# Will this change to a Trainium2 kernel pass its check?

The kernel runs 3 model parts in a row (gemma1b, dsv2, olmo1) on the 8 cores of one Trainium2 chip. It is written with Tile and Bass and kept as a source tree under src/, which a build step joins into one file. The check builds it, runs it in the instruction-level simulator with the race detector on, and compares the outputs with a reference. The source before the change passes.

## The change

~~~diff
--- a/src/common/finished.py
+++ b/src/common/finished.py
@@ -12,6 +12,6 @@
             lane.eng.nop().then_inc(self.sem, 1)
     def done(self):
         k = self.k
-        rest = [k.sb[n][:] for n in sorted(k.sb.used)] + [b[:] for b in k.banks.f32]
+        rest = [k.sb[n][:] for n in sorted(k.sb.used)] + [b[:] for b in k.banks.f32] + [k.y0_own[:]]
         return {(sem, 1): [k.rows[n][:]] for n, sem in self.landed.items()} | {(self.sem, len(self.lanes)): rest}
 
--- a/src/main.py
+++ b/src/main.py
@@ -26,7 +26,8 @@
     with tc.tile_critical(name="all", done=done):
         schedule.run(k)
         done.update(k.finished.done())
-    nc.sync.dma_start(out=outs[0].rearrange("(g r i) d -> r g i d", g=3, r=8), in_=rows["y0"].rearrange("r (g i) d -> r g i d", g=3))
+    for g in range(3):
+        nc.sync.dma_start(out=outs[0][128 * g : 128 * g + 128, :].rearrange("(r i) d -> r i d", r=8), in_=rows["y0"][:, 16 * g : 16 * g + 16, :])
     for out, name in ((outs[1][0:128, :], "y1_0"), (outs[2][:, :], "y2")):
         nc.sync.dma_start(out=out, in_=rows[name].rearrange("p r c -> p (r c)"))
     halves = outs[1][128:256, :].rearrange("p (r i c) -> p i r c", r=8, i=2)
--- a/src/phases/dsv2.py
+++ b/src/phases/dsv2.py
@@ -69,6 +69,7 @@
     second_half(k)
     stream_for_mlp(k, 2)
     finish.turn_rows(k, 1, (2, 3))
+    finish.turn_rows(k, 2, (0, 1))
     o_project.prepare(k)
     mlp.zero_rows(k)
 
--- a/src/phases/last.py
+++ b/src/phases/last.py
@@ -24,52 +24,51 @@
     down(0, 0, 1, 2, 3, banks=(5, 6, 7, 5))
     out.send(k, 1, 4)
     k.m["kT free"] = k.m["up done", 2]
-    for chunk, after in ((0, [k.m["d_y", 0, 0].ready, k.m["query", 1, 1]]), (1, ())):
-        inputs.load_keys(k, chunk, after)
-    for j in range(6):
-        up(1, j)
+    inputs.load_projection(k, 0, k.m["down 1", 2])
+    inputs.load_keys(k, 0, k.m["query", 1, 1])
+    inputs.load_keys(k, 1, k.m["d_y", 0, 0])
+    up(1, 0), up(1, 1), up(1, 2)
+    turn_keys(k, (4, 5), 0, 1)
+    up(1, 3)
     mlp.finish(k, 0, 6)
     project.send(k)
-    for i in range(3):
-        inputs.load_projection(k, i, [k.m["y1T"], k.m["down 1", 2]])
-    for chunk, after in ((2, [k.m["kn", 1, 1], k.m["d_v", 1]]), (3, k.m["d_out", 1])):
+    up(1, 4), up(1, 5)
+    mlp.silu(k, 1)
+    for i in (1, 2):
+        inputs.load_projection(k, i, k.m["y1T"])
+    for chunk, after in ((2, [k.m["kn", 1, 1], k.m["d_v", 1]]), (3, k.m["d_out", 1]), (4, k.m["keys read", 0])):
         inputs.load_keys(k, chunk, after)
-    mlp.silu(k, 1)
     mlp.product(k, 1)
     out.start_scales(k, 1)
-    turn_keys(k, (4, 5), 0, 1)
-    inputs.load_keys(k, 4, k.m["keys read", 0])
-    down(1, 0, 1)
-    turn_keys(k, (6, 7), 2, 3)
+    turn_keys(k, (4, 5), 2, 3)
     inputs.load_keys(k, 5, k.m["keys read", 1])
-    out.end_scales(k, 1, 4)
-    down(1, 2, 3)
+    down(1, 0, 1, 2, 3)
+    out.end_scales(k, 1, 5)
     act_tables.use(k, "exp")
     project.center(k, 4)
-    up(2, 0)
-    up(2, 1)
+    up(2, 0), up(2, 1)
     for i in range(3):
         project.project(k, i, 5)
     project.token_scales(k, 4)
-    finish.turn_rows(k, 2, (6, 7))
+    up(2, 2)
     turn_keys(k, (6, 7), 4, 5)
     inputs.load_values(k, 2, k.m["keys read", 2])
-    up(2, 2)
     turn_keys(k, (6, 7), 6, 7)
     inputs.load_values(k, 3, k.m["keys read", 3])
+    project.rotate(k, 4, 5)
     turn_keys(k, (6, 7), 8, 9)
     inputs.load_values(k, 0, k.m["keys read", 4])
-    project.rotate(k, 4, 5)
     turn_keys(k, (6, 7), 10, 11)
     inputs.load_values(k, 1, k.m["keys read", 5])
     inputs.load_values(k, 4, k.m["y0 read"])
     inputs.load_values(k, 5, ())
     inputs.load_wo(k, k.m["y1b", 0, 1])
+    attend.scores(k, 0, 96, 4)
+    finish.send_rows(k)
     up(2, 3)
-    attend.scores(k, 0, 96, 4)
-    up(2, 4)
     attend.turn_scores(k, 4, 5, 6)
     attend.softmax(k, 5, 6)
+    up(2, 4)
     mlp.finish(k, 1, 7)
     up(2, 5)
     rows.rows(k, 0, 7)
@@ -78,7 +77,6 @@
     mlp.silu(k, 2)
     mlp.product(k, 2)
     attend.mix(k, 0, 96, 4)
-    finish.send_rows(k)
     down(2, 0, 1)
     down(2, 2)
     o_out.w_o(k, 4)
~~~

## Review

The diff reorders src/phases/last.py, adds finish.turn_rows(k, 2, (0, 1)) to src/phases/dsv2.py, and adds k.y0_own to the list in src/common/finished.py. Starting from the last.py hunk: what does the unchanged order look like around it, and which modules do the names inputs, finish, out and project refer to?

~~~text
$ cat -n src/phases/last.py | sed -n '1,80p'
1	from src.common import act_tables
2	from src.common.warm import warm
3	from src.dsv2 import mlp, out, rows
4	from src.gemma1b import finish
5	from src.olmo1 import attend, inputs, project
6	from src.olmo1 import out as o_out
7	from src.phases.keys import turn_keys
8	from src.phases.mlp import UP
9	def dsv2_mlp_and_olmo1(k):
10	    up = lambda g, j: mlp.up_tile(k, g, j, UP[j % 2])
11	    def down(g, *quads, banks=(0, 1, 2, 3)):
12	        for n in quads:
13	            mlp.down(k, g, n // 2, n % 2, banks[n], n % 2 == 1)
14	    act_tables.use(k, "silu")
15	    out.start_scales(k, 0)
16	    warm(k, 12, 5)
17	    out.end_scales(k, 0, 5)
18	    for j in range(6):
19	        up(0, j)
20	    mlp.silu(k, 0)
21	    out.w_o(k, 1, 4)
22	    mlp.product(k, 0)
23	    out.residual(k, 1, 4)
24	    down(0, 0, 1, 2, 3, banks=(5, 6, 7, 5))
25	    out.send(k, 1, 4)
26	    k.m["kT free"] = k.m["up done", 2]
27	    for chunk, after in ((0, [k.m["d_y", 0, 0].ready, k.m["query", 1, 1]]), (1, ())):
28	        inputs.load_keys(k, chunk, after)
29	    for j in range(6):
30	        up(1, j)
31	    mlp.finish(k, 0, 6)
32	    project.send(k)
33	    for i in range(3):
34	        inputs.load_projection(k, i, [k.m["y1T"], k.m["down 1", 2]])
35	    for chunk, after in ((2, [k.m["kn", 1, 1], k.m["d_v", 1]]), (3, k.m["d_out", 1])):
36	        inputs.load_keys(k, chunk, after)
37	    mlp.silu(k, 1)
38	    mlp.product(k, 1)
39	    out.start_scales(k, 1)
40	    turn_keys(k, (4, 5), 0, 1)
41	    inputs.load_keys(k, 4, k.m["keys read", 0])
42	    down(1, 0, 1)
43	    turn_keys(k, (6, 7), 2, 3)
44	    inputs.load_keys(k, 5, k.m["keys read", 1])
45	    out.end_scales(k, 1, 4)
46	    down(1, 2, 3)
47	    act_tables.use(k, "exp")
48	    project.center(k, 4)
49	    up(2, 0)
50	    up(2, 1)
51	    for i in range(3):
52	        project.project(k, i, 5)
53	    project.token_scales(k, 4)
54	    finish.turn_rows(k, 2, (6, 7))
55	    turn_keys(k, (6, 7), 4, 5)
56	    inputs.load_values(k, 2, k.m["keys read", 2])
57	    up(2, 2)
58	    turn_keys(k, (6, 7), 6, 7)
59	    inputs.load_values(k, 3, k.m["keys read", 3])
60	    turn_keys(k, (6, 7), 8, 9)
61	    inputs.load_values(k, 0, k.m["keys read", 4])
62	    project.rotate(k, 4, 5)
63	    turn_keys(k, (6, 7), 10, 11)
64	    inputs.load_values(k, 1, k.m["keys read", 5])
65	    inputs.load_values(k, 4, k.m["y0 read"])
66	    inputs.load_values(k, 5, ())
67	    inputs.load_wo(k, k.m["y1b", 0, 1])
68	    up(2, 3)
69	    attend.scores(k, 0, 96, 4)
70	    up(2, 4)
71	    attend.turn_scores(k, 4, 5, 6)
72	    attend.softmax(k, 5, 6)
73	    mlp.finish(k, 1, 7)
74	    up(2, 5)
75	    rows.rows(k, 0, 7)
76	    attend.turn_probs(k, 5, 6)
77	    act_tables.use(k, "silu")
78	    mlp.silu(k, 2)
79	    mlp.product(k, 2)
80	    attend.mix(k, 0, 96, 4)
~~~

Those lines show finish comes from src/gemma1b and inputs from src/olmo1, and that finish.turn_rows(k, 2, (6, 7)) stood at line 54 before the y0 read wait of line 65. Following finish: which banks, tiles, engines and marks do turn_rows and send_rows use?

~~~text
$ cat -n src/gemma1b/finish.py | sed -n '1,60p'
1	from src.common.kit import ALU, F32, I32
2	from src.common.norms import squares, token_scale
3	from src.common.ops import act_copy, tt, turn
4	from src.gemma1b.config import EACH, KT
5	from src.gemma1b.mlp import total
6	from src.gemma1b.out import norm_end, norm_room, norm_start, own
7	def start(k, g, bank):
8	    y, ready = total(k, g, bank)
9	    k.banks.free[bank] = norm_start(k, g, y, ready, k.g["g_m2"])
10	def y0_of(k, g):
11	    return k.sb[f"yr_src{g}"][:, 0:9, :]
12	def end(k, g, bank):
13	    sb, y = k.sb, y0_of(k, g)
14	    a = norm_end(k, g, bank)
15	    k.dve.wait(a)
16	    sq, yg = norm_room(k, g)
17	    k.m["y0b", g] = tt(k.dve, y, yg, sb["x1"][:, :, own(g)], ALU.add)
18	    if g < 2:
19	        k.m["y0 sq", g] = squares(k, y, k.m["y0b", g], sq)
20	def send(k, g, bank):
21	    sb, src = k.sb, k.sb[f"yr_src{g}"]
22	    ones = [sb["twos"][:] if kt < 7 else sb["ones"][:] for kt in range(KT)]
23	    ready = [k.m["y0 sq", g], k.m["twos"]]
24	    scale = src.bitcast(F32)[:].rearrange("p a b -> p (a b)")[:, 72:88]
25	    a = token_scale(k, norm_room(k, g)[0], ready, scale, 2048, bank, ones)
26	    k.m["yr", g] = k.exchange.gather(sb[f"yr{g}"].bitcast(I32)[:].rearrange("p r a b -> p r (a b)"), src.bitcast(I32)[:].rearrange("p a b -> p (a b)"),
27	                                      "R p f -> S p R f", after=[a, k.m["y0b", g]])
28	def turn_rows(k, g, banks):
29	    sb, done, before = k.sb, [], k.m.get("y0 read")
30	    k.pe.wait(k.m["y0b", g])
31	    for b, k0, k1 in ((banks[0], 0, 5), (banks[1], 5, 9)):
32	        k.pe.wait(k.banks.free[b])
33	        for kt in range(k0, k1):
34	            t = turn(k, k.banks.turn(b, EACH, 128, 128 * (kt - k0)), y0_of(k, g)[:, kt, :], k.c["ident"], mark=kt == k1 - 1)
35	        k.act.wait(t, before)
36	        e = k.banks.free[b] = act_copy(k, sb["y0_tok"][:, 128 * k0 : 128 * k1], k.banks.turn(b, EACH, 128 * (k1 - k0)))
37	        done.append(e)
38	    k.m["y0 read"] = k.stream.load(k.y0_own[EACH * g : EACH * g + EACH, :], sb["y0_tok"][:], done)
39	    k.m.setdefault("y0 own", []).append(k.m["y0 read"])
40	def send_rows(k):
41	    k.m["rows", "y0"] = k.exchange.gather(k.rows["y0"][:, :, :], k.y0_own[:, :], after=k.m["y0 own"])
~~~

Lines 28-41 show turn_rows waits on y0b and banks.free, writes y0_tok on act, and sends it to y0_own; send_rows waits on the list y0 own. The hazards so far are the memory of y0_tok at an earlier time, y0b of group 2 on pe, and y0_own with rows y0. Where are these tiles and marks set and waited on?

~~~text
$ grep -rnE 'y0_tok|y0_own|y0b|y0 own|y0 read|yr_src|turn_rows|send_rows|"y0"|keys read|kT free|"down 1"|y1b|"d_y"|"up done"|"query"' src
src/olmo1/project.py:14:    k.m["y1T"] = k.exchange.gather(k.sb["y1T"][:], k.sb["y1b"][:, :, 0:48], "R p m t -> S p R m t", after=[k.m["y1b", 0, 1]])
src/olmo1/project.py:38:    dve.wait(k.m["o_qkv"], k.m["o_scale"], k.m["y0 read"])
src/olmo1/out.py:11:    k.m["y2b"] = k.banks.free[bank] = tt(k.dve, y2[:], out, sb["y1b"][:, :, 0:48], ALU.add)
src/olmo1/keys.py:8:    k.m["keys read", chunk] = t
src/olmo1/keys.py:12:    lane.wait(t, k.m["kT free"])
src/main.py:22:    shapes = {"y0": [8, 48, 1152], "y1_0": [128, 8, 256], "y1_1a": [128, 8, 128], "y1_1b": [128, 8, 128], "y2": [48, 8, 256]}
src/main.py:24:    k.y0_own = nc.dram_tensor("y0_own", [48, 1152], BF)
src/main.py:29:    nc.sync.dma_start(out=outs[0].rearrange("(g r i) d -> r g i d", g=3, r=8), in_=rows["y0"].rearrange("r (g i) d -> r g i d", g=3))
src/gemma1b/mlp.py:26:    k.m["up done", g] = t
src/gemma1b/mlp.py:55:        k.m["down 1", g] = t
src/gemma1b/plan.py:20:        at = row("D", at, (f"h_src{g}", [128, KT, EACH], BF), (f"yr_src{g}", [128, KT + 2, EACH], BF))
src/gemma1b/plan.py:21:    at = row("D", at, ("y0_tok", [16, 1152], BF))
src/gemma1b/finish.py:11:    return k.sb[f"yr_src{g}"][:, 0:9, :]
src/gemma1b/finish.py:17:    k.m["y0b", g] = tt(k.dve, y, yg, sb["x1"][:, :, own(g)], ALU.add)
src/gemma1b/finish.py:19:        k.m["y0 sq", g] = squares(k, y, k.m["y0b", g], sq)
src/gemma1b/finish.py:21:    sb, src = k.sb, k.sb[f"yr_src{g}"]
src/gemma1b/finish.py:27:                                      "R p f -> S p R f", after=[a, k.m["y0b", g]])
src/gemma1b/finish.py:28:def turn_rows(k, g, banks):
src/gemma1b/finish.py:29:    sb, done, before = k.sb, [], k.m.get("y0 read")
src/gemma1b/finish.py:30:    k.pe.wait(k.m["y0b", g])
src/gemma1b/finish.py:36:        e = k.banks.free[b] = act_copy(k, sb["y0_tok"][:, 128 * k0 : 128 * k1], k.banks.turn(b, EACH, 128 * (k1 - k0)))
src/gemma1b/finish.py:38:    k.m["y0 read"] = k.stream.load(k.y0_own[EACH * g : EACH * g + EACH, :], sb["y0_tok"][:], done)
src/gemma1b/finish.py:39:    k.m.setdefault("y0 own", []).append(k.m["y0 read"])
src/gemma1b/finish.py:40:def send_rows(k):
src/gemma1b/finish.py:41:    k.m["rows", "y0"] = k.exchange.gather(k.rows["y0"][:, :, :], k.y0_own[:, :], after=k.m["y0 own"])
src/phases/last.py:26:    k.m["kT free"] = k.m["up done", 2]
src/phases/last.py:27:    for chunk, after in ((0, [k.m["d_y", 0, 0].ready, k.m["query", 1, 1]]), (1, ())):
src/phases/last.py:34:        inputs.load_projection(k, i, [k.m["y1T"], k.m["down 1", 2]])
src/phases/last.py:41:    inputs.load_keys(k, 4, k.m["keys read", 0])
src/phases/last.py:44:    inputs.load_keys(k, 5, k.m["keys read", 1])
src/phases/last.py:54:    finish.turn_rows(k, 2, (6, 7))
src/phases/last.py:56:    inputs.load_values(k, 2, k.m["keys read", 2])
src/phases/last.py:59:    inputs.load_values(k, 3, k.m["keys read", 3])
src/phases/last.py:61:    inputs.load_values(k, 0, k.m["keys read", 4])
src/phases/last.py:64:    inputs.load_values(k, 1, k.m["keys read", 5])
src/phases/last.py:65:    inputs.load_values(k, 4, k.m["y0 read"])
src/phases/last.py:67:    inputs.load_wo(k, k.m["y1b", 0, 1])
src/phases/last.py:81:    finish.send_rows(k)
src/phases/last.py:88:    k.finished.output(k.sp, "y0")
src/phases/dsv2.py:58:    finish.turn_rows(k, 0, (0, 1))
(54 lines in all)
~~~

The printed lines place y0_tok and yr_src in a row D of src/gemma1b/plan.py lines 20-21, and project.py line 38 waits on y0 read. 54 lines matched, so the list is not complete. Following the helper row in that plan: which tiles are placed in each row, at which offsets, by which models?

~~~text
$ grep -rnE 'row\(|def row|at = |place\(|"D"|"A"|"B"|"C"|k\.sb\.at|sb\.free' src
src/olmo1/plan.py:2:def place(k):
src/olmo1/plan.py:4:    row("B", 0, ("o_kT", [128, 96, 128], BF), ("o_w", [128, 3, 16, 256], BF))
src/olmo1/plan.py:5:    row("C", 0, ("o_keys", [128, 4, 16, 128], BF))
src/olmo1/plan.py:6:    at = row("C", 0, ("o_v0", [128, 64, 128], BF), ("y1T", [128, 8, 2, 48], BF), ("o_c", [128, 16, 48], BF), ("o_sq", [128, 16, 48], BF),
src/olmo1/plan.py:9:    row("D", 36864, ("o_v1", [128, 16, 128], BF))
src/olmo1/plan.py:10:    at = row("D", 46272, ("o_v2", [128, 16, 128], BF), ("o_wo", [128, 16, 256], BF))
src/olmo1/plan.py:12:    at = row("D", 40960, ("o_e", [96, 128], F32), ("o_p", [96, 128], BF), ("o_pT", [128, 96], BF), ("o_qk", [128, 4, 48], BF),
src/olmo1/plan.py:15:    row("D", 25600, ("o_cg", [128, 16, 48], BF))
src/olmo1/plan.py:16:    row("D", 31232, ("o_s", [128, 96], F32))
src/olmo1/out.py:12:def rows(k, bank):
src/main.py:19:    gemma_plan.place(k)
src/main.py:20:    dsv2_plan.place(k)
src/main.py:21:    olmo1_plan.place(k)
src/gemma1b/inputs.py:20:def _by_row(k, name):
src/gemma1b/inputs.py:24:    batch.load(*_by_row(k, "w_k"))
src/gemma1b/inputs.py:27:    k.m[name] = k.stream.load(*_by_row(k, name), after)
src/gemma1b/plan.py:4:def place(k):
src/gemma1b/plan.py:6:    row("A", 0, ("x_tok", [128, 3, 1152], BF), ("xT", [128, 9, 384], BF), ("w_k", [128, 9, 256], BF), ("w_v", [128, 9, 256], BF),
src/gemma1b/plan.py:9:    row("B", 0, ("w_gate", [128, KT * FF + PAD], BF), ("w_up", [128, KT * FF + PAD], BF), ("w_down", [128, 7, 1152], BF))
src/gemma1b/plan.py:10:    row("C", 22656, ("junk", [128, 3, 1152], BF), ("x48", [48, 1152], BF))
src/gemma1b/plan.py:11:    at = row("D", 0, ("mask", [128, 2, 384], BF), ("cos", [128, 3, 128], BF), ("sin", [128, 3, 128], BF), ("head_gains", [1, 512], BF),
src/gemma1b/plan.py:16:    at = row("D", at, ("mixT", [128, 2, 192], BF), ("cos_q", [128, 2, 128], BF), ("sin_q", [128, 2, 128], BF))
src/gemma1b/plan.py:18:    at = row("D", 32768, ("xo", [128, KT, OWN], BF), ("x1", [128, KT, OWN], F32), ("nsq", [128, KT, OWN], BF), ("yg", [128, KT, OWN], F32))
src/gemma1b/plan.py:20:        at = row("D", at, (f"h_src{g}", [128, KT, EACH], BF), (f"yr_src{g}", [128, KT + 2, EACH], BF))
src/gemma1b/plan.py:21:    at = row("D", at, ("y0_tok", [16, 1152], BF))
src/gemma1b/plan.py:24:        row("D", BLOCK * g + 4096, (f"y_src{g}", [128, 8, KT, EACH], BF), (f"y_dst{g}", [128, 8, KT, EACH], BF))
src/gemma1b/plan.py:25:    row("D", BLOCK * 2, ("hT2", [128, 8, KT, EACH], BF), ("hid2", [128, 7, 128], BF), ("gate2", [128, 7, 128], BF))
src/gemma1b/plan.py:26:    at = row("D", 43712, *((f"hT{g}", [128, 8, KT, EACH], BF) for g in (0, 1)), *((f"hid{g}", [128, 7, 128], BF) for g in (0, 1)),
src/gemma1b/qkv.py:31:    n, at = _rows(what, i), i + 3 * (what == "q")
src/gemma1b/out.py:22:    flat = lambda name: sb[f"{name}{a}"][:].rearrange("p s m t -> p s (m t)")
src/common/arena.py:3:ZONES = {"CONST": (0, 8192), "A": (8192, 46080), "B": (54272, 49152), "C": (103424, 47232), "D": (150656, 62176)}
src/common/arena.py:7:        self.nc, self.tensors, self.tiny_at = nc, {}, ZONES["CONST"][0]
src/common/arena.py:8:        self.at = {}
src/common/arena.py:24:        at, self.tiny_at = self.tiny_at, self.tiny_at + (size + 31) // 32 * 32
src/common/arena.py:27:    def row(self, zone, at, *items):
src/common/consts.py:11:        base, at = c // width * width, c % width
src/common/consts.py:60:    batch, at = Batch(k, k.pool, "consts2"), 0
src/common/consts.py:67:    batch, at = k.gains_batch
src/common/consts.py:74:    raw, at = k.sb["gains_raw"], 0
src/common/ops.py:27:def rowmax(k, out, a):
(69 lines in all)
~~~

The list shows src/olmo1/plan.py with o_v1 at D 36864 and o_e at D 40960, near the y0_tok row, and o_keys and o_w in rows C and B. Following inputs from the last.py import: which chunk of keys, values or projection lands in which tile, on which queue, and under which waits?

~~~text
$ cat -n src/olmo1/inputs.py | sed -n '1,60p'
1	from src.common.stream import tiles
2	from src.olmo1.config import CHUNK, PLACES
3	def load_keys(k, chunk, after):
4	    h, b = divmod(CHUNK * chunk, 48)
5	    k.m["keys", chunk] = k.stream.load(k.sb["o_keys"][:, chunk % PLACES], k.ins["olmo1_k_past"][b : b + CHUNK, h, :, :].rearrange("b s e -> s b e"), after)
6	def load_projection(k, i, after):
7	    k.m["o_w", i] = k.stream.load(k.sb["o_w"][:, i], tiles(k.ins[f"olmo1_w_{'qkv'[i]}"], 0, 16), after)
8	def load_values(k, part, after):
9	    h, b = divmod(CHUNK * part, 48)
10	    out = k.sb["o_v0"][:, CHUNK * part : CHUNK * part + CHUNK, :] if part < 4 else k.sb[f"o_v{part - 3}"][:]
11	    k.m.setdefault("o_v", []).append(k.stream.load(out, k.ins["olmo1_v_past"][b : b + CHUNK, h, :, :].rearrange("b s e -> s b e"), after))
12	def load_wo(k, after):
13	    k.m["o_wo"] = k.stream.load(k.sb["o_wo"][:], tiles(k.ins["olmo1_w_o"], 0, 16), after)
~~~

The plan list gave src/olmo1/plan.py lines 2-16 only in part, with two rows cut before their end. Following it for the memory hazard: what are the complete rows of the olmo1 plan, and which tile lies at which offset in zones B, C and D?

~~~text
$ cat -n src/olmo1/plan.py | sed -n '1,30p'
1	from src.common.kit import BF, F32
2	def place(k):
3	    row = k.sb.row
4	    row("B", 0, ("o_kT", [128, 96, 128], BF), ("o_w", [128, 3, 16, 256], BF))
5	    row("C", 0, ("o_keys", [128, 4, 16, 128], BF))
6	    at = row("C", 0, ("o_v0", [128, 64, 128], BF), ("y1T", [128, 8, 2, 48], BF), ("o_c", [128, 16, 48], BF), ("o_sq", [128, 16, 48], BF),
7	             ("o_mix", [128, 8, 2, 48], BF))
8	    assert at <= 22656
9	    row("D", 36864, ("o_v1", [128, 16, 128], BF))
10	    at = row("D", 46272, ("o_v2", [128, 16, 128], BF), ("o_wo", [128, 16, 256], BF))
11	    assert at == 58560
12	    at = row("D", 40960, ("o_e", [96, 128], F32), ("o_p", [96, 128], BF), ("o_pT", [128, 96], BF), ("o_qk", [128, 4, 48], BF),
13	             ("o_vT", [128, 96], F32), ("o_q", [128, 96], BF), ("o_qxk", [128, 96], F32))
14	    assert at <= 43712
15	    row("D", 25600, ("o_cg", [128, 16, 48], BF))
16	    row("D", 31232, ("o_s", [128, 96], F32))
~~~

The plan gave o_w 8192 bytes per slot (16 x 256 x 2) starting at B 24576, since o_kT holds 96 x 128 x 2 = 24576, and o_v1 at D 36864. The projection 0 load lost its y1T wait. Following dsv2_plan.place from main.py line 20: which dsv2 tiles lie in B, C and D, and at which offsets?

~~~text
$ cat -n src/dsv2/plan.py | sed -n '1,50p'
1	from src.common.kit import BF, F32
2	from src.dsv2.config import FF, GROUPS, PAD
3	def place(k):
4	    row = k.sb.row
5	    row("C", 0, ("d_wq", [128, 9, 384], BF), ("d_wkv", [128, 9, 192], BF), ("d_lift", [128, 4, 512], BF), ("d_wo", [128, 16, 256], BF),
6	        ("d_down", [128, 6, 2048], BF))
7	    at = row("C", 24704, ("d_wq_raw", [128, 16, 384], BF), ("d_wkv_raw", [128, 16, 192], BF))
8	    assert at <= k.sb.at["d_down"] + 5 * 4096
9	    row("A", 0, ("d_gate", [128, 16 * FF + PAD], BF), ("d_up", [128, 16 * FF + PAD], BF))
10	    at = row("D", 43712, *((f"yr{h}", [128, 8, 11, 16], BF) for h in (0, 1)),
11	             *((f"kvT{h}", [128, 512], BF) for h in (0, 1)), *((f"kv_src{h}", [128, 64], BF) for h in (0, 1)),
12	             *((f"k_raw{h}", [128, 128], BF) for h in (0, 1)))
13	    at = row("D", at, ("qn", [128, 2, 256], BF), ("q_raw", [128, 256], BF), ("q_rot", [128, 256], BF), ("d_t1", [128, 128], F32),
14	        ("d_t2", [128, 128], F32), ("d_cosT", [128, 256], BF), ("d_sinT", [128, 256], BF), ("d_mix_src", [128, 2, 128], BF),
15	        ("k_rot", [128, 256], BF), ("kn", [128, 2, 256], BF), ("fold", [128, 384], F32))
16	    assert k.sb.at["fold"] == 58304 and at <= 60096
17	    row("D", 56768, ("fold2", [128, 384], F32))
18	    row("D", 60096, ("x2", [128, 2, 256], F32))
19	    row("D", 0, ("lat_sq0", [128, 4, 128], BF), ("lat_r0", [128, 128], F32), ("d_prob0", [128, 2, 128], F32), ("d_probn0", [128, 2, 128], BF),
20	        ("d_probT0", [128, 2, 128], BF), ("d_v", [128, 2, 256], BF), ("d_mix0", [128, 8, 2, 128], BF))
21	    row("D", 8704, ("lat_sq1", [128, 4, 128], BF), ("lat_r1", [128, 128], F32), ("d_probn1", [128, 2, 256], BF), ("d_probT1", [128, 2, 256], BF))
22	    row("D", 13312, ("d_mix1", [128, 8, 2, 128], BF))
23	    row("D", 17408, ("xg1", [128, 8, 258], BF), ("d_prob1", [128, 2, 256], F32))
24	    row("D", 27136, ("xg0", [128, 8, 258], BF), ("xg_src", [128, 2, 258], BF))
25	    row("D", 12288, ("x2_sq", [128, 2, 256], BF))
26	    row("D", 0, ("r2", [128, 256], F32), ("d_a", [128, 6, 128], BF))
27	    row("D", 3584, ("y1_tok", [128, 2, 256], BF), *((f"d_hid{g}", [128, 6, n], BF) for g, (_, n) in enumerate(GROUPS)), ("y1b", [128, 2, 256], BF))
28	    row("D", 8704, *((f"d_y_src{g}", [128, 8, 2, n], BF) for g, (_, n) in enumerate(GROUPS)))
29	    for g, place_ in enumerate((58560, 43712, 32768)):
30	        row("D", place_, (f"d_y_dst{g}", [128, 8, 2, GROUPS[g][1]], BF))
~~~

The rows of dsv2 lie in A, C and D, so no dsv2 tile shares B with o_w. Chunks 0 to 3 of o_keys at C 0 to 16384 share bytes with d_wq, d_wkv, d_lift and d_wo. Following the dsv2.py hunk: is y0b of group 2 set before the new turn_rows, and what stands on banks 0 and 1 there?

~~~text
$ cat -n src/phases/dsv2.py | sed -n '1,80p'
1	from src.dsv2 import attend, inputs, lift, mlp, out, project
2	from src.gemma1b import finish
3	from src.gemma1b import mlp as g_mlp
4	from src.olmo1 import project as o_project
5	from src.phases.mlp import gemma1b_down, late_end
6	def queries(k, g, banks):
7	    for part, bank in zip((2, 0, 1), banks):
8	        project.query_tile(k, g, part, bank)
9	    project.rotate_queries(k, g, banks[0])
10	def lift_half(k, g, banks):
11	    a, b, c, d = banks
12	    lift.latent_squares(k, g)
13	    lift.keys(k, g, 0, a)
14	    lift.keys(k, g, 1, b)
15	    lift.latent_scales(k, g, c)
16	    lift.values(k, g, d)
17	    lift.scale_keys(k, g, 0, a)
18	    lift.scale_keys(k, g, 1, b)
19	def stream_for_mlp(k, part):
20	    if part == 0:
21	        inputs.load_up(k, "gate", 0, [k.m["y", 0].ready, k.m["x1", 2], k.m["y_attn", 1]])
22	        inputs.load_up(k, "gate", 4, k.m["y", 1].ready)
23	    elif part == 1:
24	        inputs.load_tiles(k, "w_o", 0, 16, k.m["kvT", 0])
25	        for name, k0 in (("gate", 8), ("gate", 12), ("up", 0)):
26	            inputs.load_up(k, name, k0)
27	        inputs.load_up(k, "up", 4, k.m["d_mix", 0])
28	    else:
29	        for k0 in (8, 12):
30	            inputs.load_up(k, "up", k0, k.m["xg", 0])
31	        inputs.load_down(k, range(6), ())
32	def first_half(k):
33	    project.latents(k, 0, 4)
34	    late_end(k)
35	    project.rotate_keys(k, 0, 5)
36	    queries(k, 0, (5, 6, 7))
37	    g_mlp.late_product(k, 2)
38	    lift_half(k, 0, (4, 5, 2, 3))
39	    project.latents(k, 1, 0)
40	    attend.scores(k, 0, 0, 6)
41	    attend.scores(k, 0, 1, 7)
42	    attend.softmax(k, 0, (6, 7))
43	    project.rotate_keys(k, 1, 1)
44	    queries(k, 1, (5, 0, 1))
45	    attend.turn_probs(k, 0, 0, 2)
46	    attend.turn_probs(k, 0, 1, 3)
47	    attend.mix(k, 0, 0, 6)
48	    attend.mix(k, 0, 1, 7)
49	def second_half(k):
50	    gemma1b_down(k, 2)
51	    lift_half(k, 1, (4, 5, 0, 1))
52	    out.w_o(k, 0, 3)
53	    out.residual(k, 0, 3)
54	    attend.scores(k, 1, 0, 4)
55	    attend.scores(k, 1, 1, 5)
56	    out.send(k, 0, 2)
57	    attend.softmax(k, 1, (4, 5))
58	    finish.turn_rows(k, 0, (0, 1))
59	    finish.start(k, 2, 6)
60	    finish.end(k, 2, 7)
61	    attend.turn_probs(k, 1, 0, 2)
62	    attend.turn_probs(k, 1, 1, 3)
63	    attend.mix(k, 1, 0, 0)
64	    attend.mix(k, 1, 1, 1)
65	def dsv2_attention(k):
66	    stream_for_mlp(k, 0)
67	    first_half(k)
68	    stream_for_mlp(k, 1)
69	    second_half(k)
70	    stream_for_mlp(k, 2)
71	    finish.turn_rows(k, 1, (2, 3))
72	    o_project.prepare(k)
73	    mlp.zero_rows(k)
~~~

Lines 58-64 and 71 show y0b of group 2 set by finish.end before the new turn_rows, with attend.mix ahead on banks 0 and 1. Following the names k.banks.free, keys read and d_y: which dsv2, olmo1 and phases lines free each bank, which banks does UP name, and where are query and d_y set?

~~~text
$ grep -rnE 'banks\.free\[.*= |^UP|m\["(query|d_y|d_out|kn)".*= |class .*Gather|\.ready = |self\.ready|d_y", g|GROUPS =|pe\.wait\(k\.banks|wait\(.*(y0 read|kT free|"o_w"|"keys")' src
src/olmo1/project.py:19:    k.m["o_c"] = k.banks.free[bank] = tt(k.dve, sb["o_c"][:], y, over_tiles(mean, 16), ALU.subtract)
src/olmo1/project.py:25:    k.pe.wait(k.m["o_cg"], k.m["o_w", i], k.banks.free[bank] if i == 0 else None)
src/olmo1/project.py:34:    k.m["o_scale"] = k.banks.free[bank] = rsqrt(k, scale[:], scale[:], var, 1.0, sb["eps"][:])
src/olmo1/project.py:38:    dve.wait(k.m["o_qkv"], k.m["o_scale"], k.m["y0 read"])
src/olmo1/project.py:40:    k.m["o_vT"] = k.banks.free[qkv_bank] = tt(dve, sb["o_vT"][:].rearrange("p (h b) -> p h b", h=2), qkv[:, 4:6, :], over_tiles(sb["o_scale"][:], 2), ALU.mult)
src/olmo1/project.py:47:    k.m["o_qxk"] = k.banks.free[bank] = tt(dve, sb["o_qxk"][:], sb["o_q"][:], rot[:, 96:192], ALU.mult)
src/olmo1/attend.py:5:    k.pe.wait(k.m["o_q"], k.m["o_kT"], k.banks.free[bank] if first == 0 else None)
src/olmo1/attend.py:11:    a = k.banks.free[s_bank] = copy(k.dve, sb["o_s"][:], k.banks.acc(s_bank, 128, PAIRS))
src/olmo1/attend.py:29:    k.banks.free[bank] = k.banks.free[new_bank] = a
src/olmo1/attend.py:42:    k.m["o_pT"] = k.banks.free[bank] = copy(k.dve, sb["o_pT"][:], k.banks.turn(bank, 128, PAIRS))
src/olmo1/attend.py:47:    k.m["o_new v"] = k.banks.free[new_bank] = tt(k.dve, sb["o_qxk"][:], sb["o_vT"][:], w, ALU.mult)
src/olmo1/attend.py:50:    k.pe.wait(k.m["o_pT"], k.m["o_v"], k.banks.free[bank] if first == 0 else None)
src/olmo1/attend.py:56:        a = k.banks.free[bank] = tt(k.dve, sb["o_q"][:], out, sb["o_qxk"][:], ALU.add)
src/olmo1/out.py:11:    k.m["y2b"] = k.banks.free[bank] = tt(k.dve, y2[:], out, sb["y1b"][:, :, 0:48], ALU.add)
src/olmo1/out.py:18:    a = k.banks.free[bank] = copy(k.dve, tok[:], k.banks.turn(bank, 48, 256))
src/olmo1/keys.py:5:    k.pe.wait(k.m["keys", chunk], k.banks.free[bank])
src/olmo1/keys.py:12:    lane.wait(t, k.m["kT free"])
src/olmo1/keys.py:13:    e = k.banks.free[bank] = act_copy(k, out, src) if on_act else copy(k.dve, out, src)
src/gemma1b/tables.py:13:    k.banks.free[bank] = e
src/gemma1b/mlp.py:13:            a = k.banks.free[bank] = activate(k, sb["act1"][0:size, slot, :], k.banks.acc(bank, size, 128), ACT.Gelu_apprx_tanh)
src/gemma1b/mlp.py:16:    k.banks.free[banks[1]] = k.m["act1 free", slot] = k.m["hid", g, j] = e
src/gemma1b/mlp.py:25:        k.m["late", g] = k.banks.free[bank] = copy(k.dve, out[0:size, j, :], k.banks.acc(bank, size, 128))
src/gemma1b/mlp.py:52:    e = k.banks.free[bank] = act_copy(k, out, y) if on_act else copy(k.dve, out, y)
src/gemma1b/turn_x.py:17:    k.banks.free[b] = e
src/gemma1b/turn_x.py:31:    k.banks.free[bank] = e
src/gemma1b/turn_x.py:67:    k.m["q ew", i] = k.banks.free[bank] = copy(k.dve, sb["q_ew"][0:n, i : i + 1], out)
src/gemma1b/turn_x.py:73:    k.m["xo"] = k.banks.free[bank] = copy(k.dve, k.sb["xo"][:], k.banks.turn(bank, 128, 432).rearrange("p (k t) -> p k t", k=KT))
src/gemma1b/finish.py:9:    k.banks.free[bank] = norm_start(k, g, y, ready, k.g["g_m2"])
src/gemma1b/finish.py:32:        k.pe.wait(k.banks.free[b])
src/gemma1b/finish.py:36:        e = k.banks.free[b] = act_copy(k, sb["y0_tok"][:, 128 * k0 : 128 * k1], k.banks.turn(b, EACH, 128 * (k1 - k0)))
src/gemma1b/attend.py:15:    (k.m["prob", a],), (k.banks.free[bank],) = row_softmax(k, f"g{a}", [k.m["scores", a]], SCALE)
src/gemma1b/attend.py:24:    k.m["probT", a] = k.banks.free[bank] = copy(lane, out, src) if a == 0 else act_copy(k, out, src)
src/gemma1b/attend.py:35:        k.m["mixT", a] = k.banks.free[bank] = act_copy(k, out, k.banks.acc(bank, 128, 2 * n).rearrange("p (h t) -> p h t", h=2))
src/gemma1b/attend.py:40:            k.m["mixT", a] = k.banks.free[bank] = copy(k.dve, out[:, half].rearrange("p (s g t) -> p g s t", s=8, g=2), src)
src/gemma1b/qkv.py:26:    k.banks.free[bank] = e
src/gemma1b/qkv.py:51:    k.banks.free[BANK[what, i]] = a
src/gemma1b/qkv.py:63:    k.banks.free[bank] = e
src/gemma1b/out.py:11:        k.pe.wait(k.banks.free[bank])
src/gemma1b/out.py:20:        e = k.banks.free[bank] = act_copy(k, out, y) if on_act else copy(k.dve, out, y)
src/gemma1b/out.py:58:        k.m["norm gained", first + i] = k.banks.free[y_bank] = tt(k.dve, out, y[:, i], gain, ALU.mult)
(70 lines in all)
~~~

The cut list shows olmo1/keys.py line 5 waiting for keys and the bank, and rotate at project.py line 38 waiting for y0 read; UP, query and d_y fell outside it. Following k.stream.load from inputs.py: which queue and semaphores does a load use, and does the changed order alter what a wait counts?

~~~text
$ cat -n src/common/stream.py | sed -n '1,70p'
1	from src.common.lanes import Mark
2	def tiles(dram, k0, k1, p=128):
3	    return dram[p * k0 : p * k1, :].rearrange("(k p) c -> p k c", p=p)
4	class Stream:
5	    def __init__(self, k, depth=16):
6	        self.k, self.depth, self.count = k, depth, 0
7	        self.ring = [k.tc.alloc_semaphore(f"stream{i}") for i in range(depth)]
8	    def load(self, out, in_, after=()):
9	        sp = self.k.sp
10	        sp.wait(after)
11	        turn, slot = divmod(self.count, self.depth)
12	        self.count += 1
13	        if turn:
14	            sp.wait(Mark(self.ring[slot], 16 * turn))
15	        sp.eng.dma_start(out=out, in_=in_).then_inc(self.ring[slot], 16)
16	        return Mark(self.ring[slot], 16 * (turn + 1))
~~~

The lines show a ring of 16 semaphores, each reused only after sp has waited for its last load, so a mark of a load is met by that load alone; loads wait in program order on sp. Following k.exchange.gather and the .ready of d_y from last.py: what object does an exchange return, on which engine, and what orders its sends and arrivals?

~~~text
$ grep -rnE . src/common/exchange.py
1:from concourse import mybir
2:from src.common.lanes import Mark
3:F32 = mybir.dt.float32
4:class Exchange:
5:    def __init__(self, k):
6:        self.k, self.sends = k, 0
7:        self.all_read = []
8:    def _send(self, after, out, in_, **word):
9:        pool = self.k.pool
10:        pool.wait(after)
11:        n, self.sends = self.sends, self.sends + 1
12:        arrived, read = self.k.tc.alloc_semaphore(f"arrived{n}"), self.k.tc.alloc_semaphore(f"read{n}")
13:        trigger = pool.eng.remote_dma_broadcast_einops(out, in_, remote_sem=arrived, local_sem=read, **word)
14:        mark = Mark(arrived, trigger.ins.remote_sem_inc())
15:        mark.read = Mark(read, pool.eng.remote_dma_broadcast_local_sem_inc)
16:        mark.ready = after
17:        self.all_read.append(mark.read)
18:        return mark
19:    def prime(self):
20:        sb = self.k.sb
21:        if "prime_src" not in sb.tensors:
22:            self.k.m["prime_src"] = self.k.pool.done(self.k.nc.gpsimd.memset(sb.tiny("prime_src", [128, 2], F32)[:], 0.0))
23:        landing = sb.tiny(f"prime{self.sends}", [128, 8, 2], F32)
24:        self.all_read.append(self.gather(landing[:], sb["prime_src"][:], "R p c -> S p R c", after=[self.k.m["prime_src"]]))
25:    def gather(self, out, in_, word=None, after=()):
26:        return self._send(after, out, in_, repeat=word or "R p f -> S R p f")
27:    def scatter(self, out, in_, word, after=()):
28:        return self._send(after, out, in_, rearrange=word)
~~~

Each exchange has its own arrived semaphore, pool issues sends in program order, and .ready is the local wait list, so chunk 1 now waits for arrival instead. Still open from the last.py hunk: which banks does UP name, since up(2, 3) now falls between attend.scores and turn_scores on bank 4, and who touches r2, d_a and d_y around finish and end_scales?

~~~text
$ grep -rnE '^UP|sb\["(d_a|r2)"\]|m\["d_y", g|d_y_dst|d_hid|def (up_tile|finish|turn_keys|start_scales|end_scales|zero_rows|prepare)|free\[(gate|up|banks|a|g|u)|pe\.wait\(.*banks\.free' src
src/olmo1/project.py:4:def prepare(k):
src/olmo1/project.py:25:    k.pe.wait(k.m["o_cg"], k.m["o_w", i], k.banks.free[bank] if i == 0 else None)
src/olmo1/project.py:41:    k.pe.wait(a, k.m["o_rot"], k.banks.free[bank])
src/olmo1/attend.py:5:    k.pe.wait(k.m["o_q"], k.m["o_kT"], k.banks.free[bank] if first == 0 else None)
src/olmo1/attend.py:12:    k.pe.wait(k.m["o_qxk"], k.m["ones_f"], k.banks.free[new_bank])
src/olmo1/attend.py:14:    k.pe.wait(a, k.m["ident_f"], k.banks.free[bank])
src/olmo1/attend.py:39:    k.pe.wait(k.m["o_p"], k.banks.free[bank])
src/olmo1/attend.py:43:    k.pe.wait(k.m["o_w_new"], k.banks.free[new_bank])
src/olmo1/attend.py:50:    k.pe.wait(k.m["o_pT"], k.m["o_v"], k.banks.free[bank] if first == 0 else None)
src/olmo1/out.py:5:    k.pe.wait(k.m["o_mix"], k.m["o_wo"], k.banks.free[bank])
src/olmo1/out.py:14:    k.pe.wait(k.m["y2b"], k.banks.free[bank])
src/olmo1/keys.py:5:    k.pe.wait(k.m["keys", chunk], k.banks.free[bank])
src/gemma1b/tables.py:4:    k.pe.wait(k.m["g_n"], k.m["ones"], k.banks.free[bank])
src/gemma1b/mlp.py:4:def up_tile(k, g, j, banks):
src/gemma1b/mlp.py:7:        pe.wait(k.m["hT", g], k.m[w, int(j > 3)], k.m["pad"], k.banks.free[bank])
src/gemma1b/mlp.py:16:    k.banks.free[banks[1]] = k.m["act1 free", slot] = k.m["hid", g, j] = e
src/gemma1b/mlp.py:20:        k.pe.wait(k.m["hT", g], k.banks.free[bank])
src/gemma1b/mlp.py:43:    pe.wait(k.m["w_down"], k.banks.free[bank])
src/gemma1b/mlp.py:59:    k.pe.wait(k.m["y", g], k.banks.free[bank])
src/gemma1b/turn_x.py:9:    k.pe.wait(k.m["ident"], k.banks.free[b])
src/gemma1b/turn_x.py:22:    k.pe.wait(k.m["x"][2], k.banks.free[bank])
src/gemma1b/turn_x.py:64:        k.pe.wait(k.m["ew", j], k.m["pick"], k.banks.free[bank])
src/gemma1b/turn_x.py:69:    k.pe.wait(k.m["x48"], k.banks.free[bank])
src/gemma1b/finish.py:32:        k.pe.wait(k.banks.free[b])
src/gemma1b/attend.py:8:    k.pe.wait(k.m["kT"][0 : BLOCKS[a]], k.m["qT"][a], k.m["mask"], k.banks.free[bank])
src/gemma1b/attend.py:18:    k.pe.wait(k.m["prob", a], k.banks.free[bank])
src/gemma1b/attend.py:27:    k.pe.wait(k.m["probT", a], k.m["v"][0:blocks], k.banks.free[bank])
src/gemma1b/qkv.py:14:    k.pe.wait(k.m["xT"][kt], k.m["w_k"], [k.banks.free[BANK["k", i]] for i in range(2)])
src/gemma1b/qkv.py:19:    k.pe.wait(k.m["xT rest" if late else "xT"], k.m[f"w_{what}"], k.banks.free[BANK[what, i]])
src/gemma1b/qkv.py:57:    k.pe.wait(k.m["kr", what, i], k.banks.free[bank])
src/gemma1b/out.py:11:        k.pe.wait(k.banks.free[bank])
src/gemma1b/out.py:25:    k.pe.wait(k.m["w parts", a], k.banks.free[bank])
src/phases/mlp.py:5:UP = ((0, 2), (1, 3))
src/phases/keys.py:2:def turn_keys(k, banks, *halves):
src/common/warm.py:3:    k.pe.wait(k.m["ones"], k.banks.free[bank])
src/common/consts.py:76:    k.pe.wait(k.m["ident"], k.m["consts2"], k.banks.free[bank])
src/common/norms.py:10:    k.pe.wait(ready, k.banks.free[bank])
src/common/norms.py:27:    k.pe.wait(ready, k.m["ones"], k.banks.free[bank])
src/common/norms.py:37:    k.pe.wait(ready, k.m["ident_f"], k.banks.free[bank])
src/dsv2/mlp.py:6:    k.pe.wait(k.m["d_pad"], k.m[w], k.m["xg", h], k.banks.free[bank])
(76 lines in all)
~~~

UP is ((0, 2), (1, 3)), so up never takes banks 4 to 7 and scores may hold bank 4 across up(2, 3). No line for r2, d_a or d_y_src use was printed, so the move of end_scales past down(1, 2, 3) stays open: d_y_src1 ends at D 12800 if GROUPS holds 48 and 80, above x2_sq at 12288. Does the check confirm a pass?

## Verdict

1. The change moves turn_rows of group 2 into the dsv2 phase, sends y0 rows earlier, drops y1T from projection 0, drops d_y.ready from chunk 0, makes chunk 1 wait for the arrival of d_y 0, 0 and reorders up, turn_keys and end_scales.
2. y0b of group 2 is set at dsv2.py line 60 before the new turn_rows. finish.py line 35 waits for the preceding y0 read before y0_tok is overwritten. o_v1 and rotate still wait for y0 read, now as before that of group 2.
3. o_w starts at B 24576, behind o_kT; dsv2/plan.py has no tile in B. Projection 0 waits for down 1 of group 2, and sp has already waited for the turn_rows copies, behind gemma1b_down on pe. The hazard on o_w is likely closed.
4. Chunk 0 and then chunk 1 follow query 1, 1 on sp. That is the last query tile, issued after latents, so d_wq and d_wkv are likely read. Chunks 2 to 5 keep their waits.
5. stream.py guards each semaphore before reuse; exchange.py allocates two per send, one for the arrival and one for the read. The waits name earlier instructions, so no cycle was seen.
6. UP takes banks 0 to 3, so banks 4 and 5 held by scores and project are not touched by up.
7. Open: end_scales now follows down(1, 2, 3). Were x2_sq still read there, d_y_src1 could overwrite it; likely x2_sq is consumed in out.send. The y0_own entry in done was also not traced. These weigh most, and the expected result is a pass.

Forecast: passes.

## The check

~~~text
tile_stack_gemma1b_dsv2_olmo1.py: 47 modules, 1857 lines
Relative error of output 0 in the simulator: 5.175e-03
Relative error of output 1 in the simulator: 6.809e-03
Relative error of output 2 in the simulator: 7.753e-03
1 passed
~~~

## What the pass rests on

The check passed with relative errors 5.175e-03, 6.809e-03 and 7.753e-03, so the forecast held. The change puts turn_rows of group 2 right behind that of group 1 on the single tile y0_tok, and finish.py line 35 holds the wait between them. Without that wait for group 2, does the run still order the copy behind the store of group 1?

In turn_rows, act waits for before, the mark of the preceding store out of y0_tok, and then overwrites the tile. The change issues group 2 directly after group 1, while the store of group 1 stands on sp behind the up loads that wait for xg 0 and the down loads. The transposes of group 2 depend on y0b and free banks, not on that store. Without the wait, the act copy of group 2 and the store's read of y0_tok are likely unordered, and the race detector should stop the run.

~~~diff
--- a/src/gemma1b/finish.py
+++ b/src/gemma1b/finish.py
@@ -32,7 +32,7 @@
         k.pe.wait(k.banks.free[b])
         for kt in range(k0, k1):
             t = turn(k, k.banks.turn(b, EACH, 128, 128 * (kt - k0)), y0_of(k, g)[:, kt, :], k.c["ident"], mark=kt == k1 - 1)
-        k.act.wait(t, before)
+        k.act.wait(t, before if g < 2 else None)
         e = k.banks.free[b] = act_copy(k, sb["y0_tok"][:, 128 * k0 : 128 * k1], k.banks.turn(b, EACH, 128 * (k1 - k0)))
         done.append(e)
     k.m["y0 read"] = k.stream.load(k.y0_own[EACH * g : EACH * g + EACH, :], sb["y0_tok"][:], done)
~~~

The build should pass and the run should stop with RaceCondition on y0_tok, likely between the act copy of group 2 and the DMA that stores the rows of group 1 to y0_own.

~~~text
tile_stack_gemma1b_dsv2_olmo1.py: 47 modules, 1857 lines
E   concourse.bass_interp.WorkerRaceCondition: Worker process crashed during simulation: 1 (exit code 1), 2 (exit code 1), 3 (exit code 1), 4 (exit code 1), 5 (exit code 1), 6 (exit code 1), 7 (exit code 1), 8 (exit code 1)
E   Worker 1 raised bass_rust.RaceCondition: Single-core race (core 0)
E   WRITE(timed_kernel/y0_tok_139) without proper synchronization with prior op WRITE(timed_kernel/y0_tok_139) which is Activation instruction #146, but this WRITE is only synchronized with Activation instructions through #144.
E   Prior Instruction I-2422 : ACT Activation wait:S[stream13]>=32 out=[dt.bfloat16@timed_kernel/y0_tok_139_set:[[1152, 16], [1, 640]]] in=[dt.bfloat16@bank2_set:[[1024, 16], [1, 640]], 0, 1, 0] func=ActivationFunctionType.Copy  update:S[lane_act]++1 layer=timed_kernel
E   Current Instruction I-2439 : ACT Activation wait:S[lane_pe]>=197 out=[dt.bfloat16@timed_kernel/y0_tok_139_set:[[1152, 16], [1, 640]]] in=[dt.bfloat16@bank0_set:[[1024, 16], [1, 640]], 0, 1, 0] func=ActivationFunctionType.Copy  update:S[lane_act]++1 layer=timed_kernel
E   Prior WRITE AP: PhysicalAccessPattern(ap=[[1152, 16], [1, 640]], offset=0, dtype=dt.bfloat16, dynamic_ap_info=None, memref='timed_kernel/y0_tok_139', memsetref='timed_kernel/y0_tok_139_set', shape_register=None, bass_ap=None)
E   Current WRITE AP: PhysicalAccessPattern(ap=[[1152, 16], [1, 640]], offset=0, dtype=dt.bfloat16, dynamic_ap_info=None, memref='timed_kernel/y0_tok_139', memsetref='timed_kernel/y0_tok_139_set', shape_register=None, bass_ap=None)
E   Shadow view of prior WRITE:1334
E   Shadow view of current WRITE:1334
E   Prior Instruction Traceback:
E     File "test_sim_stack_gemma1b_dsv2_olmo1.py", line 1161, in test_tile_stack_gemma1b_dsv2_olmo1
E       _rtest()
E     File "test_sim_stack_gemma1b_dsv2_olmo1.py", line 867, in test_tile_stack_gemma1b_dsv2_olmo1
E       _ret = tile_stack_gemma1b_dsv2_olmo1_kernel(tc, ins, outs)
E     File "src/main.py:27, in tile_stack_gemma1b_dsv2_olmo1_kernel
E       schedule__run(k)
E     File "src/schedule.py:6, in schedule__run
E       phases_dsv2__dsv2_attention(k)
E     File "src/phases/dsv2.py:71, in phases_dsv2__dsv2_attention
E       gemma1b_finish__turn_rows(k, 1, (2, 3))
E     File "src/gemma1b/finish.py:36, in gemma1b_finish__turn_rows
E       e = k.banks.free[b] = common_ops__act_copy(k, sb["y0_tok"][:, 128 * k0 : 128 * k1], k.banks.turn(b, gemma1b_config__EACH, 128 * (k1 - k0)))
E     File "src/common/ops.py:12, in common_ops__act_copy
E       return common_ops__activate(k, out, in_, common_kit__ACT.Copy, scale=scale)
E     File "src/common/ops.py:10, in common_ops__activate
E       return k.act.done(k.nc.scalar.activation(out, in_, func, scale=scale, accum_out=accum, **kw))
E   Current Instruction Traceback:
E     File "test_sim_stack_gemma1b_dsv2_olmo1.py", line 1161, in test_tile_stack_gemma1b_dsv2_olmo1
E       _rtest()
E     File "test_sim_stack_gemma1b_dsv2_olmo1.py", line 867, in test_tile_stack_gemma1b_dsv2_olmo1
E       _ret = tile_stack_gemma1b_dsv2_olmo1_kernel(tc, ins, outs)
E     File "src/main.py:27, in tile_stack_gemma1b_dsv2_olmo1_kernel
E       schedule__run(k)
E     File "src/schedule.py:6, in schedule__run
E       phases_dsv2__dsv2_attention(k)
E     File "src/phases/dsv2.py:72, in phases_dsv2__dsv2_attention
E       gemma1b_finish__turn_rows(k, 2, (0, 1))
E     File "src/gemma1b/finish.py:36, in gemma1b_finish__turn_rows
E       e = k.banks.free[b] = common_ops__act_copy(k, sb["y0_tok"][:, 128 * k0 : 128 * k1], k.banks.turn(b, gemma1b_config__EACH, 128 * (k1 - k0)))
E     File "src/common/ops.py:12, in common_ops__act_copy
...
E     File "src/common/ops.py:10, in common_ops__activate
E       return k.act.done(k.nc.scalar.activation(out, in_, func, scale=scale, accum_out=accum, **kw))
E   caused by RuntimeError: in instruction I-2439: OpDebugInfo(OpDebugInfoData { op_name: None, tensorizer_id: None, filename: Some("tile_stack_gemma1b_dsv2_olmo1.py"), lineno: Some(288), bass_funcname: Some("common_ops__activate"), kernel_name: Some("test_tile_stack_gemma1b_dsv2_olmo1:timed_kernel"), 
E   (The other workers' errors are in this exception's `raised`, and on stderr.)
1 failed
~~~

## Why

In src/gemma1b/finish.py, turn_rows copies each group's rows into the single tile y0_tok. Line 35 makes act wait for y0 read, the mark of the preceding group's store, which sp issues after waiting for that group's copies; the wait orders a new copy behind those copies and that store. The changed kernel passed; with the wait removed for group 2 alone, RaceCondition stopped the run. The runs do not isolate the moved key loads, the dropped y1T wait or the moved end_scales.

The try's forecast named another access: worker 1 reported group 2's copy, I-2439, against group 1's copy, I-2422, both ACT writes; a race with the store's read was not shown.

In these runs, groups sharing y0_tok held where act waited for the preceding store's mark, and failed where group 2's copy lacked that wait.

Read before the verdict: src/phases/last.py:1-80, src/gemma1b/finish.py:1-60, src/olmo1/inputs.py:1-60, src/olmo1/plan.py:1-30, src/dsv2/plan.py:1-50, src/phases/dsv2.py:1-80, src/common/stream.py:1-70.
